# Will this change to a Trainium2 kernel pass its check?

The kernel runs 3 model parts in a row (fnetl, yuan, dsdec) on the 8 cores of one Trainium2 chip. It is written with Tile and Bass and kept as a source tree under src/, which a build step joins into one file. The check builds it, runs it in the instruction-level simulator with the race detector on, and compares the outputs with a reference. The source before the change passes.

## The change

~~~diff
--- a/src/common/arena.py
+++ b/src/common/arena.py
@@ -18,13 +18,13 @@
     def __init__(self, stages):
         self.stages = {s: i for i, s in enumerate(stages)}
         self.buffers, self.parts = {}, {}
-    def add(self, name, shape, first, last, dtype=BF16, parts=1):
+    def add(self, name, shape, first, last, dtype=BF16, parts=1, axis=1):
         assert name not in self.parts, name
         self.parts[name] = parts
         shape = list(shape)
         if parts > 1:
-            assert shape[1] % parts == 0
-            shape[1] //= parts
+            assert shape[axis] % parts == 0
+            shape[axis] //= parts
         for i in range(parts):
             one = f"{name}.{i}" if parts > 1 else name
             born = first[i] if isinstance(first, tuple) else first
@@ -56,6 +56,10 @@
             return self[name][:, k]
         per = self.plan.buffers[f"{name}.0"].shape[1]
         return self[f"{name}.{k // per}"][:, k % per]
+    def block(self, name, k, b, m):
+        width = self.plan.buffers[f"{name}.0"].shape[2]
+        lo = 256 * b % width + m
+        return self[f"{name}.{256 * b // width}"][:, k, lo : lo + 255 : 2]
     def bank(self, shape, dtype=F32, name="bank"):
         n = 1
         for s in shape[1:]:
--- a/src/common/places.py
+++ b/src/common/places.py
@@ -1,31 +1,33 @@
 PLACES = {
-    "d_rope": 0, "d_pdiag": 0, "d_mix": 0, "d_h4": 0, "d_part": 0, "y_rot": 256, "d_gc": 256, "vec_raw": 512,
-    "y_cos": 512, "d_x4": 768, "d_rope_vec": 1152, "y_wg.3": 1280, "d_hid": 2304, "y_tail": 2304, "d_y": 2304,
-    "y_rows": 6400, "d_yT": 6400, "f_all0": 6784, "y_hsend": 6784, "y_sta": 6784, "d_sq": 6784, "y_mixa": 7040,
-    "y_sqa": 7296, "d_wuv": 7552, "y_rsend": 9600, "y_wd.3": 9600, "f_cen": 10880, "f_w_up.1": 11904, "y_q": 13696,
-    "y_hid": 13696, "f_y": 14976, "f_sin_d.2": 16000, "f_hid": 16000, "y_res": 17536, "d_h": 17536, "d_wg.2": 17536,
-    "d_qn": 18304, "d_krraw": 18304, "d_krrow": 18368, "d_qr": 18432, "d_wuk": 18816, "y_pa": 18816, "y_stb": 19584,
-    "f_x.3": 20096, "y_pta": 20864, "d_wukT": 20864, "y_sin": 21120, "y_sin_rows": 22144, "d_rope_rows": 22400,
-    "y_mask": 22656, "y_cos_rest": 22912, "y_cos_rows": 23040, "y_xa": 23040, "y_wg.2": 23296, "ident": 28800,
-    "y_wu.1": 29056, "ones": 34560, "f_all1": 34816, "y_n": 34816, "y_mallb": 34816, "d_wo.1": 34816,
-    "y_partb": 34816, "f_part0": 36864, "d_wo.0": 38912, "f_x.4": 39936, "y_twice": 39936, "f_sin_t": 41984,
-    "d_lat.0": 43008, "f_cos_d.1": 43264, "d_wd.1": 44288, "f_mixed": 47360, "y_recvb": 48384, "f_cos_t": 49920,
-    "f_w_up.0": 51200, "y_xallb": 51200, "f_w_down.0": 55296, "d_pall": 57856, "y_wg.0": 59392, "f_cos_d.2": 64896,
-    "y_wd.0": 64896, "y_hall": 68992, "d_wq.1": 68992, "d_wg.0": 68992, "f_xT1": 74112, "d_newT": 74496,
-    "d_opart": 74496, "d_krT": 74560, "y_sin_rest": 74752, "d_turn": 74880, "d_qsend": 75136, "d_ctx": 75264,
-    "vec": 75712, "f_x.0": 75904, "y_stallb": 75904, "y_xb": 76928, "onesf": 77952, "f_w_down.1": 78464, "d_x": 78464,
-    "y_wd.2": 79232, "f_xT0": 82560, "power": 83328, "y_wk.0": 83392, "y_wd.4": 83392, "f_g_b": 87488,
-    "y_wd.1": 87488, "f_res": 89536, "vec_rows": 90944, "d_ctxall": 91584, "y_wu.2": 91968, "f_sin_d.3": 97472,
-    "f_part1": 97472, "parts_in": 97472, "f_x.1": 101568, "d_ql": 103616, "y_stalla": 104384, "y_wg.1": 104640,
-    "d_which": 110144, "y_wu.3": 110208, "y_wu.0": 115712, "f_cos_d.3": 121216, "d_lat.2": 121216, "d_wd.3": 121216,
-    "f_cos_d.0": 125312, "d_wd.0": 125312, "d_pnew": 129408, "f_x.2": 129600, "y_xalla": 129600, "y_wv.1": 131648,
-    "y_ptb": 131648, "y_h2a": 131648, "y_sqb": 131648, "d_rotT": 131648, "d_wu.1": 131648, "y_mixb": 133696,
-    "f_own": 135744, "y_v": 135744, "vec_blocks": 137792, "y_wq.1": 137984, "y_wd.5": 137984, "y_wo.1": 142080,
-    "d_latT.2": 142080, "d_wu.2": 142080, "y_wq.0": 146176, "d_pT": 147584, "d_wd.2": 147584, "d_qrp": 150272,
-    "d_new": 150464, "f_sin_d.1": 151488, "d_lat.1": 151488, "d_wd.5": 151680, "f_n": 155584, "f_sin_d.0": 157632,
-    "d_rotn": 159680, "d_wg.1": 159680, "f_recv1": 162752, "y_h": 162752, "d_wkv": 162752, "d_latT.1": 165184,
-    "d_wu.0": 165184, "y_wo.0": 168000, "d_wu.3": 170688, "f_recv0": 172096, "y_k": 172096, "d_latT.0": 173376,
-    "d_wd.4": 176192, "y_wk.1": 177344, "y_resin": 181440, "d_wq.0": 181568, "d_wg.3": 181568, "y_wv.0": 182720,
-    "f_turned": 186816, "d_qrecv": 187712, "y_malla": 188288, "d_p": 188288, "f_b_b": 188416,
+    "f_cos_d.0": 0, "d_lat.0": 0, "d_mix": 0, "d_pall": 0, "f_cos_d.1": 4096, "d_wd.0": 6144, "y_tail": 6144,
+    "d_y": 6144, "f_cos_d.2": 8192, "d_lat.1": 8192, "y_rows": 10240, "d_yT": 10240, "f_cos_d.3": 12288,
+    "d_wd.1": 12288, "f_sin_d.0": 16384, "d_lat.2": 16384, "d_wd.2": 18432, "f_sin_d.1": 20480, "f_recv0": 24576,
+    "y_xallb": 24576, "y_partb0": 24576, "y_partb1": 29312, "f_g_b": 29824, "f_xT0": 31872, "y_cos_rows": 32512,
+    "y_wg.0": 32768, "y_recvb0": 34048, "y_wg.1": 38272, "y_recvb1": 38784, "d_x4": 43520, "y_wg.2": 43776,
+    "d_h4": 45056, "d_part": 45056, "d_hid": 45824, "y_wg.3": 49280, "y_wu.0": 54784, "y_wu.1": 60288,
+    "y_wu.2": 65792, "y_wu.3": 71296, "f_recv1": 76800, "y_wd.0": 76800, "f_w_down.0": 82048, "f_cen": 82048,
+    "y_wd.1": 82944, "f_b_b": 86144, "f_xT1": 88192, "y_sin_rows": 88832, "y_hall": 89088, "y_wd.2": 89088,
+    "y_wq.0": 94208, "y_wd.3": 95232, "f_w_down.1": 98304, "y_n": 98304, "y_hsend": 100352, "parts_in": 101376,
+    "f_w_up.0": 102400, "f_part0": 102400, "vec_rows": 106496, "d_turn": 107008, "d_rope_rows": 107264,
+    "y_wq.1": 107520, "y_ptb": 107520, "d_latT.0": 107520, "d_pT": 107520, "d_wd.3": 107520, "d_pdiag": 109056,
+    "y_pta": 109568, "y_sqa": 109568, "y_wk.0": 111616, "d_wu.0": 113664, "f_w_up.1": 115712, "f_part1": 115712,
+    "y_mallb": 115712, "d_latT.1": 115712, "d_wu.1": 119168, "f_sin_d.2": 119808, "y_twice": 119808, "y_wo.0": 123904,
+    "d_latT.2": 123904, "d_wu.2": 124672, "y_wo.1": 128000, "d_opart": 130176, "d_ctx": 130944, "y_wk.1": 132096,
+    "d_wq.0": 132096, "d_wg.0": 132096, "y_wv.0": 136192, "d_wg.1": 137600, "d_wq.1": 138240, "y_wv.1": 140288,
+    "d_krrow": 143104, "d_newT": 143232, "d_krT": 143296, "d_krraw": 143360, "f_all0": 144384, "f_y": 144384,
+    "y_hid": 144384, "y_v": 146432, "d_rotn": 148224, "d_wg.2": 148224, "f_all1": 149504, "y_h": 151296,
+    "d_wkv": 151296, "d_wukT": 153728, "d_wg.3": 153728, "f_sin_d.3": 154624, "f_hid": 154624, "y_mixa": 155776,
+    "d_h": 155776, "y_sta": 156032, "y_malla": 156416, "d_qn": 156544, "d_qr": 156672, "d_wuk": 158464,
+    "y_pa": 158464, "f_cos_t": 158720, "y_sqb": 159232, "d_rotT": 159232, "d_wu.3": 159232, "y_cos_rest": 160000,
+    "y_sin_rest": 160128, "vec_raw": 160256, "d_rope_vec": 160384, "f_res": 160512, "y_res": 160512, "y_mixb": 161792,
+    "y_resin": 161920, "y_h2a": 162816, "f_x.0": 163200, "y_q": 163200, "y_cos": 164480, "f_x.1": 165248,
+    "d_wuv": 165376, "f_x.2": 167296, "y_xalla": 167424, "d_new": 169472, "f_x.3": 170496, "y_k": 170496,
+    "d_wo.0": 170496, "y_rsend": 171776, "f_x.4": 172544, "d_wo.1": 172544, "y_sin": 173056, "f_own": 174592,
+    "d_wo.2": 174592, "f_mixed": 176640, "d_wo.3": 176640, "y_stallb": 178688, "f_sin_t": 179200, "y_xb": 179712,
+    "y_mask": 180480, "d_ql": 180736, "onesf": 181504, "y_rot": 182016, "d_gc": 182016, "d_qsend": 183040,
+    "f_n": 183616, "d_x": 183616, "y_stb": 184384, "d_p": 184384, "f_turned": 185664, "d_sq": 186496,
+    "d_qrecv": 187264, "ident": 187840, "ones": 188096, "d_ctxall": 188352, "vec": 188736, "vec_blocks": 188928,
+    "d_rope": 189120, "y_xa": 189376, "y_stalla": 189632, "d_pnew": 189888, "d_qrp": 190080, "power": 190272,
+    "d_which": 190336,
 }
 
--- a/src/common/stream.py
+++ b/src/common/stream.py
@@ -1,14 +1,15 @@
 from src.common.base import P
 RING = 10
 class Load:
-    def __init__(self, name, src, dst, clear):
-        self.name, self.src, self.dst, self.clear = name, src, dst, clear
+    def __init__(self, name, pieces, clear):
+        self.name, self.pieces, self.clear = name, pieces, clear
 class Stream:
     def __init__(self, tc, arena):
         self.tc, self.nc, self.arena, self.queue, self.issued = tc, tc.nc, arena, [], 0
         self.ring = [tc.alloc_semaphore(f"stream_{i}") for i in range(RING)]
-    def add(self, name, src, dst=None, clear=None):
-        self.queue.append(Load(name, src, dst, clear))
+    def add(self, name, *pieces, clear=None):
+        pieces = [q if isinstance(q, tuple) else (q, lambda t: t[:]) for q in pieces]
+        self.queue.append(Load(name, pieces, clear))
     def mark(self, name):
         self.queue.append(name)
     def advance(self, stage):
@@ -26,18 +27,24 @@
         self.issued += 1
         if load.clear:
             self.nc.gpsimd.memset(load.clear(tile), 0.0)
-        with self.tc.tile_critical(name=f"load_{self.issued}", done={(sem, 16): [tile]}):
-            self.nc.sync.dma_start(out=load.dst(tile) if load.dst else tile[:], in_=load.src).then_inc(sem, 16)
+        with self.tc.tile_critical(name=f"load_{self.issued}", done={(sem, 16 * len(load.pieces)): [tile]}):
+            for src, dst in load.pieces:
+                self.nc.sync.dma_start(out=dst(tile), in_=src).then_inc(sem, 16)
 def by_block(s, ins, name, key, step):
     w = ins[key].rearrange("(b p m) n -> p b m n", p=P, m=2)
     for i in range(8 // step):
-        view = lambda t: t[:].rearrange("p (b m) n -> p b m n", m=2)
-        s.add(name if step == 8 else f"{name}.{i}", w[:, i * step : (i + 1) * step], view)
-def by_rows(s, ins, name, key, tiles):
+        pieces = [(w[:, i * step : (i + 1) * step, m, :], lambda t, m=m: t[:, m::2, :]) for m in range(2)]
+        s.add(name if step == 8 else f"{name}.{i}", *pieces)
+def by_columns(s, ins, name, key, tiles, parts):
     w = ins[key]
-    rows = w.shape[0]
-    for i in range(tiles):
-        n = min(P, rows - P * i)
-        clear = (lambda t, n=n: t[: P - n, :, :]) if n < P else None
-        s.add(f"{name}.{i}", w[P * i : P * i + n, :], lambda t, n=n: t[P - n :, 0, :], clear)
+    rows, width = w.shape[0], 2048 // parts
+    full = rows // P
+    for i in range(parts):
+        cols = slice(width * i, width * (i + 1))
+        pieces = [(w[: P * full, cols].rearrange("(k p) n -> p k n", p=P), lambda t: t[:, :full, :])]
+        clear, n = None, rows - P * full
+        if n:
+            pieces.append((w[P * full :, cols], lambda t, n=n: t[P - n :, full, :]))
+            clear = lambda t, n=n: t[: P - n, full, :]
+        s.add(f"{name}.{i}", *pieces, clear=clear)
 
--- a/src/dsdec/output.py
+++ b/src/dsdec/output.py
@@ -4,7 +4,6 @@
 from src.common.rows import to_rows
 from src.dsdec.config import B, CT, HEADS, HID, KT, T
 from src.dsdec.normed import rms_columns
-COLS = [slice(256 * (o // 2) + o % 2, 256 * (o // 2 + 1), 2) for o in range(KT)]
 def mix(tc, a):
     nc = tc.nc
     bank = a.bank((P, HEADS, T))
@@ -15,7 +14,7 @@
     nc.vector.tensor_copy(a["d_mix"][:], bank[:])
     part = a.bank((P, KT, T))
     for o in range(KT):
-        chain(nc, part[:, o, :], ((a.at("d_wo", h)[:, COLS[o]], a["d_mix"][:, h, :]) for h in range(HEADS)))
+        chain(nc, part[:, o, :], ((a.block("d_wo", h, o // 2, o % 2), a["d_mix"][:, h, :]) for h in range(HEADS)))
     nc.vector.tensor_copy(a["d_opart"][:], part[:])
 def gate_up(tc, a, pool, first, second):
     nc = tc.nc
@@ -34,7 +33,7 @@
     nc = tc.nc
     part = a.bank((P, KT, T))
     for o in range(KT):
-        chain(nc, part[:, o, :], ((a.at("d_wd", j)[:, COLS[o]], a["d_hid"][:, j, :]) for j in range(6)))
+        chain(nc, part[:, o, :], ((a.block("d_wd", j, o // 2, o % 2), a["d_hid"][:, j, :]) for j in range(6)))
     nc.vector.tensor_copy(a["d_part"][:], part[:])
 def final(tc, a, out):
     nc = tc.nc
--- a/src/dsdec/plan.py
+++ b/src/dsdec/plan.py
@@ -1,5 +1,5 @@
 from src.common.base import F32, MESH, P
-from src.common.stream import by_block, by_rows
+from src.common.stream import by_block, by_columns
 from src.dsdec.config import B, C, CT, D, HEADS, HIDC, KT, KVC, ROT, ROWS, S, SEND, ST, T
 SPEC = {
     "dsdec_w_q": (None, MESH),
@@ -24,10 +24,10 @@
     p.add("d_wq", (P, KT, HEADS * 192), "y_attn", "d_q", parts=2)
     p.add("d_wkv", (P, KT * KVC + P - KVC), "y_attn", "d_q")
     p.add("d_gc", (B, C), "y_attn", "d_kv")
-    p.add("d_wo", (P, HEADS, D), "d_in", "d_mix", parts=2)
+    p.add("d_wo", (P, HEADS, D), "d_in", "d_mix", parts=4, axis=2)
     p.add("d_wg", (P, KT, HIDC), ("d_kv", "d_kv", "d_attn", "d_attn"), "d_gu", parts=4)
     p.add("d_wu", (P, KT, HIDC), "d_ctx", "d_gu", parts=4)
-    p.add("d_wd", (P, 6, D), "d_mix", "d_down", parts=6)
+    p.add("d_wd", (P, 6, D), "d_mix", "d_down", parts=4, axis=2)
     p.add("d_rope", (P, P), "start", "d_kv")
     p.add("d_turn", (P, P), "start", "f_up")
     p.add("d_rope_rows", (2, 4, 32), "start", "f_up")
@@ -64,17 +64,17 @@
     p.add("d_y", (T, D), "d_out", "d_out")
 def cache_loads(s, ins):
     for b in range(B):
-        s.add(f"d_lat.{b}", ins["dsdec_lat_past"][b].rearrange("(p t) c -> p t c", p=P), lambda x: x[:, 0])
-    s.add("d_rotn", ins["dsdec_rot_past"].rearrange("b (p t) c -> p b t c", p=P))
+        s.add(f"d_lat.{b}", (ins["dsdec_lat_past"][b].rearrange("(t p) c -> p t c", p=P), lambda x: x[:, 0]))
+    s.add("d_rotn", *[(ins["dsdec_rot_past"][b].rearrange("(t p) c -> p t c", p=P), lambda x, b=b: x[:, b]) for b in range(B)])
     s.add("d_wuk", ins["dsdec_w_uk"].rearrange("(p k) h e -> p k h e", p=P))
     s.add("d_wuv", ins["dsdec_w_uv"].rearrange("(p k) h e -> p k h e", p=P))
 def weights(s, ins):
     by_block(s, ins, "d_wq", "dsdec_w_q", 4)
     w = ins["dsdec_w_kv"].rearrange("(b p m) n -> p b (m n)", p=P, m=2)
-    s.add("d_wkv", w, lambda t: t[:, : KT * KVC].rearrange("p (b x) -> p b x", b=8), lambda t: t[:, KT * KVC :])
+    s.add("d_wkv", (w, lambda t: t[:, : KT * KVC].rearrange("p (b x) -> p b x", b=8)), clear=lambda t: t[:, KT * KVC :])
     s.add("d_gc", ins["dsdec_g_c"].rearrange("(o d) -> o d", o=1).to_broadcast([B, C]))
-    by_rows(s, ins, "d_wo", "dsdec_w_o", 2)
+    by_columns(s, ins, "d_wo", "dsdec_w_o", 2, 4)
     by_block(s, ins, "d_wg", "dsdec_w_gate", 2)
     by_block(s, ins, "d_wu", "dsdec_w_up", 2)
-    by_rows(s, ins, "d_wd", "dsdec_w_down", 6)
+    by_columns(s, ins, "d_wd", "dsdec_w_down", 6, 4)
 
--- a/src/schedule.py
+++ b/src/schedule.py
@@ -14,7 +14,6 @@
 from src.fnetl.config import CHUNKS
 from src.yuan import attend, enter, finish as yfinish, mlp as ymlp, oproj, qkv, tables
 from src.yuan import plan as yplan
-from src.yuan.mlp import SLOTS
 STAGES = ("start", "f_dft", "f_up", "f_down", "f_out", "y_qkv", "y_attn", "y_o", "y_gu", "y_down",
           "d_in", "d_q", "d_kv", "d_attn", "d_ctx", "d_mix", "d_gu", "d_down", "b_rows", "d_out", "end")
 GATHER, TO_EACH = "repeat", "rearrange"
@@ -81,16 +80,23 @@
         ex.wait(3)
         ex.wait(4)
         ymlp.scale_input(tc, a, pool, "b")
-    mlp = [project, scale] + [lambda j=j: ymlp.gate_up_b(tc, a, pool, j) for j in range(6)]
-    return Filler(mlp + [lambda r=r, m=m: ymlp.down_b(tc, a, r, m) for r, m in SLOTS])
+    mlp, banks = [project, scale], {}
+    for j in range(6):
+        mlp += [lambda j=j: ymlp.gate_b(tc, a, banks, j), lambda j=j: ymlp.up_b(tc, a, pool, banks, j)]
+    return Filler(mlp + [lambda r=r, m=m: ymlp.down_b(tc, a, r, m) for m in range(2) for r in range(8)])
+def bulk_send(a, ex, m):
+    ex.send(m, a[f"y_recvb{m}"][:], a[f"y_partb{m}"][:], TO_EACH, "R p S t -> S p R t")
 def bulk_rows(tc, a, ex, y1, outs):
-    part = a["y_partb"][:].rearrange("p s m t -> p s (m t)")
-    ex.send(0, a["y_recvb"][:].rearrange("p r m t -> p r (m t)"), part, TO_EACH, "R p S x -> S p R x")
+    nc = tc.nc
+    bulk_send(a, ex, 1)
     yfinish.tail(tc, a, outs[1])
-    ex.wait(0)
-    yfinish.rows(tc, a)
-    ex.send(1, y1.rearrange("r p t c -> r p (t c)"), a["y_rows"][:].rearrange("p t c -> p (t c)"), GATHER, "R p x -> S R p x")
-    ex.wait(1)
+    banks = yfinish.own(nc, a)
+    for m in range(2):
+        ex.wait(m)
+        yfinish.add(nc, a, banks, m)
+    yfinish.rows(nc, a, banks)
+    ex.send(2, y1.rearrange("r p t c -> r p (t c)"), a["y_rows"][:].rearrange("p t c -> p (t c)"), GATHER, "R p x -> S R p x")
+    ex.wait(2)
     yfinish.store(tc, y1, outs[1])
 def last_tokens(tc, a, s, ex, pool, cached, mlp):
     nc = tc.nc
@@ -128,8 +134,8 @@
     query.run(tc, a, lambda: cached.take(2))
     ex.send(7, a["d_qrecv"][:], a["d_qsend"][:], TO_EACH, "R p S x -> S p R x")
     cached.rest()
+    mlp.take(1)
     s.advance("d_q")
-    mlp.take(2)
     ex.wait(7)
     dattend.gather_queries(nc, a)
     newkey.rows(tc, a, pool)
@@ -140,29 +146,31 @@
     dattend.scores(nc, a, banks, 1024)
     s.advance("d_kv")
     normalized(nc, pool, banks, ROWS, SCALE)
-    mlp.take(1)
+    mlp.take(3)
     s.advance("d_attn")
     dattend.context(nc, a)
     flat = a["d_ctx"][:].rearrange("p s k h -> p s (k h)")
     ex.send(8, a["d_ctxall"][:].rearrange("p r k h -> p r (k h)"), flat, TO_EACH, "R p S x -> S p R x")
     s.advance("d_ctx")
-    mlp.take(2)
+    mlp.take(3)
     ex.wait(8)
     output.mix(tc, a)
     ex.send(9, a["parts_in"][:], a["d_opart"][:], GATHER, "R p k t -> S p R k t")
-    mlp.take(2)
+    mlp.take(6)
     s.advance("d_mix")
     ex.wait(9)
 def ends(tc, a, s, ex, pool, mlp, y1, outs):
-    output.gate_up(tc, a, pool, lambda: mlp.take(6), lambda: mlp.take(2))
+    output.gate_up(tc, a, pool, lambda: mlp.take(4), lambda: mlp.take(2))
     s.advance("d_gu")
     output.down(tc, a)
-    ex.send(2, a["d_pall"][:], a["d_part"][:], GATHER, "R p k t -> S p R k t")
+    ex.send(3, a["d_pall"][:], a["d_part"][:], GATHER, "R p k t -> S p R k t")
+    mlp.take(len(mlp.pieces) - 8)
+    bulk_send(a, ex, 0)
     mlp.rest()
     s.advance("d_down")
     bulk_rows(tc, a, ex, y1, outs)
     s.advance("b_rows")
-    ex.wait(2)
+    ex.wait(3)
     output.final(tc, a, outs[2])
 def load_order(s, ins):
     fplan.loads(s, ins)
@@ -170,10 +178,10 @@
     s.mark("x1")
     fplan.late_loads(s, ins)
     yplan.attention_weights(s, ins)
+    s.mark("parts")
     yplan.gate_weights(s, ins)
-    s.mark("parts")
+    s.mark("y0")
     yplan.up_weights(s, ins)
-    s.mark("y0")
     yplan.down_weights(s, ins)
     dplan.cache_loads(s, ins)
     dplan.weights(s, ins)
@@ -204,6 +212,6 @@
             last_tokens(tc, a, s, ex, pool, cached, mlp)
             nc.sync.dma_start(out=outs[0][:, :], in_=y0[:, :])
             dsdec(tc, a, s, ex, pool, cached, mlp)
-        with exchange(tc, [a["y_recvb"][:], y1.rearrange("r p t c -> r p (t c)"), a["d_pall"][:]], 3) as ex, tc.manual_schedule(engines=ENGINES):
+        with exchange(tc, [a["y_recvb0"][:], a["y_recvb1"][:], y1.rearrange("r p t c -> r p (t c)"), a["d_pall"][:]], 4) as ex, tc.manual_schedule(engines=ENGINES):
             ends(tc, a, s, ex, pool, mlp, y1, outs)
 
--- a/src/yuan/finish.py
+++ b/src/yuan/finish.py
@@ -3,15 +3,18 @@
 from src.common.rows import to_rows
 from src.yuan.config import BULK, NEXT
 PIECES = ((0, P), (P, P), (2 * P, BULK - 2 * P))
-def rows(tc, a):
-    nc = tc.nc
+def own(nc, a):
+    banks = [a.bank((P, 2, P)) for _ in PIECES]
+    for t, ((lo, n), bank) in enumerate(zip(PIECES, banks)):
+        x = a["y_xb"][:, :, lo : lo + n] if t < 2 else a["y_xa"][:, :, :n]
+        weave(nc, [(bank[:n, m, :], x[:, m, :], a["ident"][:], m == 0) for m in range(2)])
+    return banks
+def add(nc, a, banks, m):
+    for (lo, n), bank in zip(PIECES, banks):
+        weave(nc, [(bank[:n, m, :], a[f"y_recvb{m}"][:, r, lo : lo + n], a["ident"][:], False) for r in range(8)])
+def rows(nc, a, banks):
     nc.gpsimd.memset(a["y_rows"][:, 2, :], 0.0)
-    for t, (lo, n) in enumerate(PIECES):
-        bank = a.bank((P, 2, P))
-        x = a["y_xb"][:, :, lo : lo + n] if t < 2 else a["y_xa"][:, :, :n]
-        steps = [(bank[:n, m, :], x[:, m, :], a["ident"][:], m == 0) for m in range(2)]
-        steps += [(bank[:n, m, :], a["y_recvb"][:, r, m, lo : lo + n], a["ident"][:], False) for m in range(2) for r in range(8)]
-        weave(nc, steps)
+    for t, ((_, n), bank) in enumerate(zip(PIECES, banks)):
         out = a["y_rows"][:n, t, :].rearrange("t (p m) -> t m p", m=2)
         (nc.vector.tensor_copy if t % 2 else nc.scalar.copy)(out, bank[:n, :, :])
 def store(tc, gathered, out):
--- a/src/yuan/mlp.py
+++ b/src/yuan/mlp.py
@@ -28,24 +28,25 @@
         for bank, w in zip(banks, ("y_wg", "y_wu")):
             products(nc, a, w, bank[:, j, :], "a", j)
     silu_times(nc, pool, a["y_hid"][:, :, 256:], banks[0][:], banks[1][:], "y_a")
-def gate_up_b(tc, a, pool, j):
+def gate_b(tc, a, banks, j):
+    banks[j] = [a.bank((P, 256)) for _ in range(2)]
+    products(tc.nc, a, "y_wg", banks[j][0][:], "b", j)
+def up_b(tc, a, pool, banks, j):
     nc = tc.nc
-    banks = [a.bank((P, 256)) for _ in range(2)]
-    for bank, w in zip(banks, ("y_wg", "y_wu")):
-        products(nc, a, w, bank[:], "b", j)
-    silu_times(nc, pool, a["y_hid"][:, j, :256], banks[0][:], banks[1][:], "y_b")
+    products(nc, a, "y_wu", banks[j][1][:], "b", j)
+    silu_times(nc, pool, a["y_hid"][:, j, :256], banks[j][0][:], banks[j][1][:], "y_b")
 def down_a(tc, a):
     nc = tc.nc
     bank = a.bank((P, KT, T - BULK))
     for b in range(8):
         for m in range(2):
-            pairs = [(a.at("y_wd", j)[:, 256 * b + m : 256 * (b + 1) : 2], a["y_hid"][:, j, BULK:]) for j in range(6)]
+            pairs = [(a.block("y_wd", j, b, m), a["y_hid"][:, j, BULK:]) for j in range(6)]
             chain(nc, bank[:, 2 * b + m, :], pairs)
     nc.vector.tensor_copy(a["y_pa"][:], bank[:])
 def down_b(tc, a, r, m):
     nc = tc.nc
     b = block_of(r)
     bank = a.bank((P, BULK))
-    chain(nc, bank[:], ((a.at("y_wd", j)[:, 256 * b + m : 256 * (b + 1) : 2], a["y_hid"][:, j, :BULK]) for j in range(6)))
-    (nc.vector.tensor_copy if m else nc.scalar.copy)(a["y_partb"][:, r, m, :], bank[:])
+    chain(nc, bank[:], ((a.block("y_wd", j, b, m), a["y_hid"][:, j, :BULK]) for j in range(6)))
+    (nc.vector.tensor_copy if r % 2 else nc.scalar.copy)(a[f"y_partb{m}"][:, r, :], bank[:])
 
--- a/src/yuan/plan.py
+++ b/src/yuan/plan.py
@@ -1,5 +1,5 @@
 from src.common.base import BLOCK_AXES, F32, MESH, P
-from src.common.stream import by_block, by_rows
+from src.common.stream import by_block, by_columns
 from src.yuan.config import BULK, D, HEADS, HIDC, KT, NEXT, T, TOK
 SPEC = {
     "yuan_w_q": (None, MESH),
@@ -16,7 +16,7 @@
     p.add("y_wo", (P, KT, 256), "start", "y_down", parts=2)
     p.add("y_wg", (P, KT, HIDC), "start", "d_mix", parts=4)
     p.add("y_wu", (P, KT, HIDC), "start", "d_mix", parts=4)
-    p.add("y_wd", (P, 6, D), ("y_qkv",) * 3 + ("y_attn",) * 3, "d_down", parts=6)
+    p.add("y_wd", (P, 6, D), ("y_qkv",) * 2 + ("y_attn",) * 2, "d_down", parts=4, axis=2)
     for n in ("y_cos", "y_sin"):
         p.add(f"{n}_rows", (P, 2, 64), "start", "f_up")
         p.add(f"{n}_rest", (64, 64), "start", "f_up")
@@ -51,10 +51,11 @@
     p.add("y_stalla", (8, 64), "y_qkv", "d_mix", F32)
     p.add("y_stallb", (8, 256), "y_qkv", "d_mix", F32)
     p.add("parts_in", (P, 8, KT, NEXT), "y_qkv", "d_gu")
-    p.add("y_recvb", (P, 8, 2, BULK), "d_gu", "b_rows")
     p.add("y_hid", (P, 6, T), "y_gu", "d_down")
     p.add("y_pa", (P, KT, NEXT), "y_down", "d_q")
-    p.add("y_partb", (P, 8, 2, BULK), "d_gu", "d_out")
+    for m in range(2):
+        p.add(f"y_recvb{m}", (P, 8, BULK), "d_gu", "b_rows")
+        p.add(f"y_partb{m}", (P, 8, BULK), "d_gu", "d_out")
     p.add("y_rows", (P, 3, 256), "b_rows", "b_rows")
     p.add("y_tail", (NEXT, D), "b_rows", "b_rows")
 def loads(s, ins):
@@ -74,5 +75,5 @@
 def up_weights(s, ins):
     by_block(s, ins, "y_wu", "yuan_w_up", 2)
 def down_weights(s, ins):
-    by_rows(s, ins, "y_wd", "yuan_w_down", 6)
+    by_columns(s, ins, "y_wd", "yuan_w_down", 6, 4)
 
~~~

## Review

The change moves arena offsets, splits stream loads into pieces and splits the bulk exchange in two. The first question is how src/schedule.py orders the marks and exchanges today.

~~~text
$ cat -n src/schedule.py | sed -n '1,80p'
1	from concourse import bass
2	from src.common import consts
3	from src.common.arena import Arena, Plan, Scratch
4	from src.common.base import BF16, ENGINES
5	from src.common.exchange import exchange
6	from src.common.ordering import Filler
7	from src.common.softmax import normalized
8	from src.common.stream import Stream
9	from src.dsdec import attend as dattend, cache, newkey, output, query, tables as dtables
10	from src.dsdec import plan as dplan
11	from src.dsdec.config import ROWS, SCALE
12	from src.fnetl import dft, finish as ffinish, mlp as fmlp
13	from src.fnetl import plan as fplan
14	from src.fnetl.config import CHUNKS
15	from src.yuan import attend, enter, finish as yfinish, mlp as ymlp, oproj, qkv, tables
16	from src.yuan import plan as yplan
17	from src.yuan.mlp import SLOTS
18	STAGES = ("start", "f_dft", "f_up", "f_down", "f_out", "y_qkv", "y_attn", "y_o", "y_gu", "y_down",
19	          "d_in", "d_q", "d_kv", "d_attn", "d_ctx", "d_mix", "d_gu", "d_down", "b_rows", "d_out", "end")
20	GATHER, TO_EACH = "repeat", "rearrange"
21	def make_plan():
22	    p = Plan(STAGES)
23	    consts.plan(p, "start", "end")
24	    fplan.buffers(p)
25	    yplan.buffers(p)
26	    dplan.buffers(p)
27	    p.place()
28	    return p
29	def gated_waits(s, ex, first, mark, ap, stage):
30	    def last():
31	        ex.wait(first + CHUNKS - 1)
32	        s.gate(mark, ap, stage)
33	    return [lambda c=c: ex.wait(first + c) for c in range(CHUNKS - 1)] + [last]
34	def fnetl(tc, a, s, pool, ins, y0):
35	    nc = tc.nc
36	    outs_of = [a[f"f_all{c}"][:] for c in range(CHUNKS)] + [fmlp.received(a, c) for c in range(CHUNKS)]
37	    outs_of += [a["y_hall"][:], a["y_resin"][:], y0[:, :]]
38	    with exchange(tc, outs_of, len(outs_of)) as ex:
39	        dft.turn_tables(nc, a)
40	        dft.mix_positions(nc, a)
41	        halves = dft.mix_features(nc, a)
42	        consts.widen(tc, a)
43	        dft.norm(nc, a, pool, halves)
44	        for c in range(CHUNKS):
45	            dft.turn_norm(nc, a, c)
46	            ex.send(c, a[f"f_all{c}"][:], a[f"f_xT{c}"][:], GATHER, "R p k t -> S p R k t")
47	        dft.residual(nc, a)
48	        s.advance("f_dft")
49	        consts.turn_blocks(tc, a)
50	        tables.masks(tc, a)
51	        dtables.build(tc, a)
52	        tables.ropes(tc, a)
53	        fmlp.up(tc, a, gated_waits(s, ex, 0, "x1", a[f"f_all{CHUNKS - 1}"][:], "f_dft"))
54	        s.advance("f_up")
55	        for c in range(CHUNKS):
56	            fmlp.down(tc, a, c)
57	            flat = a[f"f_part{c}"][:].rearrange("p s k t -> p s (k t)")
58	            ex.send(CHUNKS + c, fmlp.received(a, c), flat, TO_EACH, "R p S x -> S p R x")
59	        s.advance("f_down")
60	        for k in range(8):
61	            qkv.fold(tc, a, "y_wq", k)
62	        ffinish.run(tc, a, pool, gated_waits(s, ex, CHUNKS, "parts", fmlp.received(a, CHUNKS - 1), "f_down"))
63	        enter.scaled(tc, a, pool)
64	        ex.send(4, a["y_hall"][:], a["y_hsend"][:], GATHER, "R p k t -> S p R k t")
65	        enter.residual(tc, a)
66	        ex.send(5, a["y_resin"][:].rearrange("p r m t -> p r (m t)"), a["y_rsend"][:].rearrange("p s d m t -> p (s d) (m t)"), TO_EACH, "R p S x -> S p R x")
67	        for w in "kv":
68	            for k in range(8):
69	                qkv.fold(tc, a, f"y_w{w}", k)
70	        ex.send(6, y0[:, :], a["f_y"][:], GATHER, "R p d -> S (R p) d")
71	        for i in (4, 5, 6):
72	            ex.wait(i)
73	    s.gate("y0", a["y_hall"][:], "f_out")
74	def mlp_pieces(tc, a, ex, pool):
75	    def project():
76	        ex.wait(2)
77	        oproj.run(tc, a, "b")
78	        ex.send(3, a["y_xallb"][:], a["y_xb"][:], GATHER, "R p m t -> S p R m t")
79	        ex.send(4, a["y_stallb"][:], a["y_stb"][:], GATHER, "R p t -> S (R p) t")
80	    def scale():
~~~

This part asks where the filler pieces, the sends and the stream advances stand after line 80, so that piece counts can be added up later.

~~~text
$ cat -n src/schedule.py | sed -n '81,160p'
81	        ex.wait(3)
82	        ex.wait(4)
83	        ymlp.scale_input(tc, a, pool, "b")
84	    mlp = [project, scale] + [lambda j=j: ymlp.gate_up_b(tc, a, pool, j) for j in range(6)]
85	    return Filler(mlp + [lambda r=r, m=m: ymlp.down_b(tc, a, r, m) for r, m in SLOTS])
86	def bulk_rows(tc, a, ex, y1, outs):
87	    part = a["y_partb"][:].rearrange("p s m t -> p s (m t)")
88	    ex.send(0, a["y_recvb"][:].rearrange("p r m t -> p r (m t)"), part, TO_EACH, "R p S x -> S p R x")
89	    yfinish.tail(tc, a, outs[1])
90	    ex.wait(0)
91	    yfinish.rows(tc, a)
92	    ex.send(1, y1.rearrange("r p t c -> r p (t c)"), a["y_rows"][:].rearrange("p t c -> p (t c)"), GATHER, "R p x -> S R p x")
93	    ex.wait(1)
94	    yfinish.store(tc, y1, outs[1])
95	def last_tokens(tc, a, s, ex, pool, cached, mlp):
96	    nc = tc.nc
97	    bulk = attend.Bulk(nc, a, pool)
98	    attention = Filler(bulk.pieces())
99	    bank = attend.last_scores(nc, a)
100	    bulk.scores(0)
101	    attend.last_mix(nc, a, attend.last_weights(nc, a, pool, bank))
102	    ex.send(0, a["y_malla"][:], a["y_mixa"][:], GATHER, "R p m t -> S p R m t")
103	    attention.take(3)
104	    s.advance("y_attn")
105	    ex.wait(0)
106	    oproj.run(tc, a, "a")
107	    ex.send(1, a["y_xalla"][:], a["y_xa"][:], GATHER, "R p m t -> S p R m t")
108	    ex.send(5, a["y_stalla"][:], a["y_sta"][:], GATHER, "R p t -> S (R p) t")
109	    attention.rest()
110	    ex.send(2, a["y_mallb"][:], a["y_mixb"][:], GATHER, "R p m t -> S p R m t")
111	    s.advance("y_o")
112	    ex.wait(1)
113	    ex.wait(5)
114	    ymlp.scale_input(tc, a, pool, "a")
115	    ymlp.gate_up_a(tc, a, pool)
116	    cached.take(2)
117	    s.advance("y_gu")
118	    ymlp.down_a(tc, a)
119	    ex.send(6, a["parts_in"][:], a["y_pa"][:], GATHER, "R p k t -> S p R k t")
120	    mlp.take(1)
121	    cached.take(3)
122	    s.advance("y_down")
123	    ex.wait(6)
124	def dsdec(tc, a, s, ex, pool, cached, mlp):
125	    nc = tc.nc
126	    query.enter(tc, a, pool, lambda: cached.take(4))
127	    s.advance("d_in")
128	    query.run(tc, a, lambda: cached.take(2))
129	    ex.send(7, a["d_qrecv"][:], a["d_qsend"][:], TO_EACH, "R p S x -> S p R x")
130	    cached.rest()
131	    s.advance("d_q")
132	    mlp.take(2)
133	    ex.wait(7)
134	    dattend.gather_queries(nc, a)
135	    newkey.rows(tc, a, pool)
136	    banks = []
137	    for lo in (0, 512):
138	        dattend.scores(nc, a, banks, lo)
139	    newkey.columns(tc, a)
140	    dattend.scores(nc, a, banks, 1024)
141	    s.advance("d_kv")
142	    normalized(nc, pool, banks, ROWS, SCALE)
143	    mlp.take(1)
144	    s.advance("d_attn")
145	    dattend.context(nc, a)
146	    flat = a["d_ctx"][:].rearrange("p s k h -> p s (k h)")
147	    ex.send(8, a["d_ctxall"][:].rearrange("p r k h -> p r (k h)"), flat, TO_EACH, "R p S x -> S p R x")
148	    s.advance("d_ctx")
149	    mlp.take(2)
150	    ex.wait(8)
151	    output.mix(tc, a)
152	    ex.send(9, a["parts_in"][:], a["d_opart"][:], GATHER, "R p k t -> S p R k t")
153	    mlp.take(2)
154	    s.advance("d_mix")
155	    ex.wait(9)
156	def ends(tc, a, s, ex, pool, mlp, y1, outs):
157	    output.gate_up(tc, a, pool, lambda: mlp.take(6), lambda: mlp.take(2))
158	    s.advance("d_gu")
159	    output.down(tc, a)
160	    ex.send(2, a["d_pall"][:], a["d_part"][:], GATHER, "R p k t -> S p R k t")
~~~

The stream class is changed by the patch. The question is how advance and issue choose a load, which semaphore of the ring is used, and what checks that a tile place is free.

~~~text
$ cat -n src/common/stream.py | sed -n '1,50p'
1	from src.common.base import P
2	RING = 10
3	class Load:
4	    def __init__(self, name, src, dst, clear):
5	        self.name, self.src, self.dst, self.clear = name, src, dst, clear
6	class Stream:
7	    def __init__(self, tc, arena):
8	        self.tc, self.nc, self.arena, self.queue, self.issued = tc, tc.nc, arena, [], 0
9	        self.ring = [tc.alloc_semaphore(f"stream_{i}") for i in range(RING)]
10	    def add(self, name, src, dst=None, clear=None):
11	        self.queue.append(Load(name, src, dst, clear))
12	    def mark(self, name):
13	        self.queue.append(name)
14	    def advance(self, stage):
15	        self.now = -1 if stage is None else self.arena.plan.stages[stage]
16	        while self.queue and not isinstance(self.queue[0], str) and self.arena.plan.free_after(self.queue[0].name) <= self.now:
17	            self.issue(self.queue.pop(0))
18	    def gate(self, name, ap, stage):
19	        assert self.queue[0] == name, self.queue[0]
20	        self.queue.pop(0)
21	        self.nc.sync.keepalive_nop([self.nc.sync.lower_ap(ap)])
22	        self.advance(stage)
23	    def issue(self, load):
24	        tile = self.arena[load.name]
25	        sem = self.ring[self.issued % RING]
26	        self.issued += 1
27	        if load.clear:
28	            self.nc.gpsimd.memset(load.clear(tile), 0.0)
29	        with self.tc.tile_critical(name=f"load_{self.issued}", done={(sem, 16): [tile]}):
30	            self.nc.sync.dma_start(out=load.dst(tile) if load.dst else tile[:], in_=load.src).then_inc(sem, 16)
31	def by_block(s, ins, name, key, step):
32	    w = ins[key].rearrange("(b p m) n -> p b m n", p=P, m=2)
33	    for i in range(8 // step):
34	        view = lambda t: t[:].rearrange("p (b m) n -> p b m n", m=2)
35	        s.add(name if step == 8 else f"{name}.{i}", w[:, i * step : (i + 1) * step], view)
36	def by_rows(s, ins, name, key, tiles):
37	    w = ins[key]
38	    rows = w.shape[0]
39	    for i in range(tiles):
40	        n = min(P, rows - P * i)
41	        clear = (lambda t, n=n: t[: P - n, :, :]) if n < P else None
42	        s.add(f"{name}.{i}", w[P * i : P * i + n, :], lambda t, n=n: t[P - n :, 0, :], clear)
~~~

The arena gains an axis argument and a block method. The question is how the arena turns PLACES into tiles, what it asserts on overlaps, and how bank allocates PSUM.

~~~text
$ cat -n src/common/arena.py | sed -n '1,80p'
1	from src.common.base import BF16, F32, P
2	from src.common.places import PLACES
3	SBUF_BYTES = 188 * 1024
4	BANK_BYTES = 2048
5	BANKS = 8
6	def size_of(dtype):
7	    return 4 if dtype == F32 else 2
8	class Buffer:
9	    def __init__(self, name, shape, dtype, first, last):
10	        self.name, self.shape, self.dtype, self.first, self.last, self.at = name, list(shape), dtype, first, last, None
11	        n = size_of(dtype)
12	        for s in self.shape[1:]:
13	            n *= s
14	        self.bytes = (n + 63) // 64 * 64
15	    def meets(self, other):
16	        return self.first <= other.last and other.first <= self.last
17	class Plan:
18	    def __init__(self, stages):
19	        self.stages = {s: i for i, s in enumerate(stages)}
20	        self.buffers, self.parts = {}, {}
21	    def add(self, name, shape, first, last, dtype=BF16, parts=1):
22	        assert name not in self.parts, name
23	        self.parts[name] = parts
24	        shape = list(shape)
25	        if parts > 1:
26	            assert shape[1] % parts == 0
27	            shape[1] //= parts
28	        for i in range(parts):
29	            one = f"{name}.{i}" if parts > 1 else name
30	            born = first[i] if isinstance(first, tuple) else first
31	            self.buffers[one] = Buffer(one, shape, dtype, self.stages[born], self.stages[last])
32	    def place(self):
33	        buffers = list(self.buffers.values())
34	        assert PLACES.keys() == self.buffers.keys(), sorted(PLACES.keys() ^ self.buffers.keys())
35	        for b in buffers:
36	            b.at = PLACES[b.name]
37	            assert b.at + b.bytes <= SBUF_BYTES, f"{b.name} ends at {b.at + b.bytes}"
38	        for i, b in enumerate(buffers):
39	            for o in buffers[:i]:
40	                assert not (b.meets(o) and b.at < o.at + o.bytes and o.at < b.at + b.bytes), f"{b.name} and {o.name} collide"
41	    def free_after(self, name):
42	        b = self.buffers[name]
43	        older = [o.last for o in self.buffers.values() if o is not b and o.at < b.at + b.bytes and b.at < o.at + o.bytes and o.last < b.first]
44	        return max(older, default=-1)
45	class Arena:
46	    def __init__(self, tc, plan, sbuf, psum):
47	        self.tc, self.plan, self.sbuf, self.psum, self.tiles = tc, plan, sbuf, psum, {}
48	    def __getitem__(self, name):
49	        if name not in self.tiles:
50	            b = self.plan.buffers[name]
51	            self.tiles[name] = self.sbuf.tile(b.shape, b.dtype, name=name, offset=b.at)
52	        return self.tiles[name]
53	    def at(self, name, k):
54	        parts = self.plan.parts[name]
55	        if parts == 1:
56	            return self[name][:, k]
57	        per = self.plan.buffers[f"{name}.0"].shape[1]
58	        return self[f"{name}.{k // per}"][:, k % per]
59	    def bank(self, shape, dtype=F32, name="bank"):
60	        n = 1
61	        for s in shape[1:]:
62	            n *= s
63	        assert n * size_of(dtype) <= BANK_BYTES and shape[0] <= P
64	        return self.psum.tile(list(shape), dtype, name=name, tag="bank")
65	class Scratch:
66	    def __init__(self, small, work):
67	        self.small, self.work = small, work
68	    def tile(self, shape, dtype, name):
69	        n = size_of(dtype)
70	        for s in shape[1:]:
71	            n *= s
72	        return (self.work if n > 1024 else self.small).tile(shape, dtype, name=name)
~~~

At each advance, loads issue in queue order while the older buffers on their bytes have ended and no mark stands in front, and a ring of 10 semaphores is reused; place asserts against collisions. The hazards named so far are ring semaphore reuse, buffers sharing bytes, and PSUM banks held by split pieces. This part asks how the Yuan plan bounds its buffers and orders its loads.

~~~text
$ cat -n src/yuan/plan.py | sed -n '1,80p'
1	from src.common.base import BLOCK_AXES, F32, MESH, P
2	from src.common.stream import by_block, by_rows
3	from src.yuan.config import BULK, D, HEADS, HIDC, KT, NEXT, T, TOK
4	SPEC = {
5	    "yuan_w_q": (None, MESH),
6	    "yuan_w_k": (None, MESH),
7	    "yuan_w_v": (None, MESH),
8	    "yuan_w_o": (None, BLOCK_AXES),
9	    "yuan_w_gate": (None, MESH),
10	    "yuan_w_up": (None, MESH),
11	    "yuan_w_down": (MESH, None),
12	}
13	def buffers(p):
14	    for w in "qkv":
15	        p.add(f"y_w{w}", (P, KT, HEADS * P), "start", "y_qkv", parts=2)
16	    p.add("y_wo", (P, KT, 256), "start", "y_down", parts=2)
17	    p.add("y_wg", (P, KT, HIDC), "start", "d_mix", parts=4)
18	    p.add("y_wu", (P, KT, HIDC), "start", "d_mix", parts=4)
19	    p.add("y_wd", (P, 6, D), ("y_qkv",) * 3 + ("y_attn",) * 3, "d_down", parts=6)
20	    for n in ("y_cos", "y_sin"):
21	        p.add(f"{n}_rows", (P, 2, 64), "start", "f_up")
22	        p.add(f"{n}_rest", (64, 64), "start", "f_up")
23	        p.add(n, (P, T), "f_up", "y_qkv")
24	    p.add("y_twice", (P, 3, 2, 64), "f_up", "f_up")
25	    p.add("y_rot", (P, P), "start", "y_qkv")
26	    p.add("y_mask", (P, P), "start", "y_o")
27	    p.add("y_n", (80, 1024), "f_out", "f_out")
28	    p.add("y_hsend", (P, 8, TOK), "f_out", "y_qkv")
29	    p.add("y_rsend", (P, 4, 2, 2, TOK), "f_out", "y_qkv")
30	    p.add("y_hall", (P, 8, 8, TOK), "f_dft", "y_qkv")
31	    p.add("y_resin", (P, 8, 2, TOK), "f_dft", "y_qkv")
32	    p.add("y_res", (P, 2, T), "y_qkv", "y_down")
33	    p.add("y_h", (P, 8, T), "y_qkv", "y_qkv")
34	    p.add("y_q", (P, HEADS, T), "y_qkv", "y_o")
35	    p.add("y_k", (P, HEADS, T), "y_qkv", "y_o")
36	    p.add("y_v", (P, 3, HEADS * P), "y_qkv", "y_o")
37	    p.add("y_pta", (P, 3, P), "y_attn", "y_attn")
38	    p.add("y_ptb", (P, HEADS, 2, 256), "y_attn", "y_o")
39	    p.add("y_mixa", (P, HEADS, 64), "y_attn", "y_gu")
40	    p.add("y_mixb", (P, HEADS, 256), "y_attn", "y_down")
41	    for g, n in (("a", 64), ("b", 256)):
42	        stage = {"a": "y_o", "b": "y_down"}[g]
43	        p.add(f"y_x{g}", (P, 2, n), stage, "b_rows")
44	        p.add(f"y_sq{g}", (P, 2, n), stage, stage)
45	        p.add(f"y_st{g}", (1, n), stage, {"a": "y_down", "b": "d_kv"}[g], F32)
46	    p.add("y_h2a", (P, 8, 2, 64), "y_gu", "y_gu")
47	    p.add("y_malla", (P, 8, HEADS, 64), "y_qkv", "y_down")
48	    p.add("y_mallb", (P, 8, HEADS, 256), "y_qkv", "y_down")
49	    p.add("y_xalla", (P, 8, 2, 64), "y_qkv", "d_mix")
50	    p.add("y_xallb", (P, 8, 2, 256), "y_qkv", "d_mix")
51	    p.add("y_stalla", (8, 64), "y_qkv", "d_mix", F32)
52	    p.add("y_stallb", (8, 256), "y_qkv", "d_mix", F32)
53	    p.add("parts_in", (P, 8, KT, NEXT), "y_qkv", "d_gu")
54	    p.add("y_recvb", (P, 8, 2, BULK), "d_gu", "b_rows")
55	    p.add("y_hid", (P, 6, T), "y_gu", "d_down")
56	    p.add("y_pa", (P, KT, NEXT), "y_down", "d_q")
57	    p.add("y_partb", (P, 8, 2, BULK), "d_gu", "d_out")
58	    p.add("y_rows", (P, 3, 256), "b_rows", "b_rows")
59	    p.add("y_tail", (NEXT, D), "b_rows", "b_rows")
60	def loads(s, ins):
61	    for name, key in (("y_cos", "yuan_cos"), ("y_sin", "yuan_sin")):
62	        s.add(f"{name}_rows", ins[key][:256, :].rearrange("(t p) e -> p t e", p=P))
63	        s.add(f"{name}_rest", ins[key][256:, :])
64	def attention_weights(s, ins):
65	    for w in "qkv":
66	        src = ins[f"yuan_w_{w}"].rearrange("(h p k) n -> p h k n", h=2, p=P)
67	        for h in range(2):
68	            s.add(f"y_w{w}.{h}", src[:, h])
69	    src = ins["yuan_w_o"].rearrange("(k p) n -> p k n", p=P)
70	    for h in range(2):
71	        s.add(f"y_wo.{h}", src[:, 8 * h : 8 * h + 8])
72	def gate_weights(s, ins):
73	    by_block(s, ins, "y_wg", "yuan_w_gate", 2)
74	def up_weights(s, ins):
75	    by_block(s, ins, "y_wu", "yuan_w_up", 2)
76	def down_weights(s, ins):
77	    by_rows(s, ins, "y_wd", "yuan_w_down", 6)
~~~

The position order of the past cache changes in the dsdec plan. This part asks what shapes and stages the dsdec buffers have and in which order they load.

~~~text
$ cat -n src/dsdec/plan.py | sed -n '1,80p'
1	from src.common.base import F32, MESH, P
2	from src.common.stream import by_block, by_rows
3	from src.dsdec.config import B, C, CT, D, HEADS, HIDC, KT, KVC, ROT, ROWS, S, SEND, ST, T
4	SPEC = {
5	    "dsdec_w_q": (None, MESH),
6	    "dsdec_w_kv": (None, MESH),
7	    "dsdec_lat_past": (MESH, None, None),
8	    "dsdec_rot_past": (MESH, None, None),
9	    "dsdec_w_uk": (None, MESH, None),
10	    "dsdec_w_uv": (None, MESH, None),
11	    "dsdec_w_o": (MESH, None),
12	    "dsdec_w_gate": (None, MESH),
13	    "dsdec_w_up": (None, MESH),
14	    "dsdec_w_down": (MESH, None),
15	}
16	def buffers(p):
17	    p.add("d_lat", (P, B, ST, C), "f_up", "d_ctx", parts=B)
18	    p.add("d_latT", (P, B, CT, S), ("y_gu", "d_in", "d_q"), "d_attn", parts=B)
19	    p.add("d_rotn", (P, B, ST, ROT), "f_out", "d_q")
20	    p.add("d_rotT", (ROT, B, S), "d_q", "d_attn")
21	    p.add("d_wuk", (P, CT, HEADS, P), "f_out", "y_gu")
22	    p.add("d_wukT", (P, HEADS, C), "y_gu", "d_q")
23	    p.add("d_wuv", (P, CT, HEADS, P), "f_out", "d_mix")
24	    p.add("d_wq", (P, KT, HEADS * 192), "y_attn", "d_q", parts=2)
25	    p.add("d_wkv", (P, KT * KVC + P - KVC), "y_attn", "d_q")
26	    p.add("d_gc", (B, C), "y_attn", "d_kv")
27	    p.add("d_wo", (P, HEADS, D), "d_in", "d_mix", parts=2)
28	    p.add("d_wg", (P, KT, HIDC), ("d_kv", "d_kv", "d_attn", "d_attn"), "d_gu", parts=4)
29	    p.add("d_wu", (P, KT, HIDC), "d_ctx", "d_gu", parts=4)
30	    p.add("d_wd", (P, 6, D), "d_mix", "d_down", parts=6)
31	    p.add("d_rope", (P, P), "start", "d_kv")
32	    p.add("d_turn", (P, P), "start", "f_up")
33	    p.add("d_rope_rows", (2, 4, 32), "start", "f_up")
34	    p.add("d_rope_vec", (P, 2), "start", "f_up", F32)
35	    p.add("d_x", (P, KT, T), "d_in", "b_rows")
36	    p.add("d_sq", (P, KT, T), "d_in", "d_gu")
37	    p.add("d_h", (P, KT, T), "d_in", "d_kv")
38	    p.add("d_qn", (P, HEADS, T), "d_q", "d_q")
39	    p.add("d_qr", (P, T), "d_q", "d_q")
40	    p.add("d_qsend", (P, 8, SEND), "start", "d_attn")
41	    p.add("d_qrecv", (P, 8, SEND), "y_qkv", "d_attn")
42	    p.add("d_krrow", (B, ROT), "d_kv", "d_kv")
43	    p.add("d_newT", (P, CT, B), "d_kv", "d_attn")
44	    p.add("d_new", (P, C), "start", "d_ctx")
45	    p.add("d_krT", (ROT, B), "d_kv", "d_attn")
46	    p.add("d_krraw", (ROT, B), "d_kv", "d_kv")
47	    p.add("d_ql", (P, B, CT, 32), "start", "d_attn")
48	    p.add("d_qrp", (ROT, B, 32), "start", "d_attn")
49	    p.add("d_p", (ROWS, S + 1), "d_attn", "d_ctx")
50	    p.add("d_pT", (P, ST, ROWS), "d_ctx", "d_ctx")
51	    p.add("d_pdiag", (ROWS, ROWS), "d_ctx", "d_ctx")
52	    p.add("d_pnew", (P, ROWS), "start", "d_ctx")
53	    p.add("d_which", (ROWS, B), "start", "d_ctx")
54	    p.add("d_ctx", (P, 8, CT * B, 2), "d_ctx", "d_gu")
55	    p.add("d_ctxall", (P, 8, CT * B, 2), "y_qkv", "d_mix")
56	    p.add("d_mix", (P, HEADS, T), "d_mix", "d_mix")
57	    p.add("d_opart", (P, KT, T), "d_mix", "d_down")
58	    p.add("d_x4", (P, KT, T), "d_gu", "d_out", F32)
59	    p.add("d_h4", (P, KT, T), "d_gu", "d_gu")
60	    p.add("d_hid", (P, 6, T), "d_gu", "d_down")
61	    p.add("d_part", (P, KT, T), "d_down", "d_out")
62	    p.add("d_pall", (P, 8, KT, T), "d_gu", "d_out")
63	    p.add("d_yT", (P, KT, T), "d_out", "d_out")
64	    p.add("d_y", (T, D), "d_out", "d_out")
65	def cache_loads(s, ins):
66	    for b in range(B):
67	        s.add(f"d_lat.{b}", ins["dsdec_lat_past"][b].rearrange("(p t) c -> p t c", p=P), lambda x: x[:, 0])
68	    s.add("d_rotn", ins["dsdec_rot_past"].rearrange("b (p t) c -> p b t c", p=P))
69	    s.add("d_wuk", ins["dsdec_w_uk"].rearrange("(p k) h e -> p k h e", p=P))
70	    s.add("d_wuv", ins["dsdec_w_uv"].rearrange("(p k) h e -> p k h e", p=P))
71	def weights(s, ins):
72	    by_block(s, ins, "d_wq", "dsdec_w_q", 4)
73	    w = ins["dsdec_w_kv"].rearrange("(b p m) n -> p b (m n)", p=P, m=2)
74	    s.add("d_wkv", w, lambda t: t[:, : KT * KVC].rearrange("p (b x) -> p b x", b=8), lambda t: t[:, KT * KVC :])
75	    s.add("d_gc", ins["dsdec_g_c"].rearrange("(o d) -> o d", o=1).to_broadcast([B, C]))
76	    by_rows(s, ins, "d_wo", "dsdec_w_o", 2)
77	    by_block(s, ins, "d_wg", "dsdec_w_gate", 2)
78	    by_block(s, ins, "d_wu", "dsdec_w_up", 2)
79	    by_rows(s, ins, "d_wd", "dsdec_w_down", 6)
~~~

The past cache is now read as (t p) instead of (p t). This part asks how src/dsdec/attend.py pairs positions between scores, mask and context.

~~~text
$ cat -n src/dsdec/attend.py | sed -n '1,80p'
1	from src.common.base import ALU, BF16, P
2	from src.common.pe import chain, flip, weave
3	from src.common.softmax import normalized
4	from src.dsdec.config import B, CT, HEADS, QCOLS, ROT, ROWS, S, SCALE, ST
5	def gather_queries(nc, a):
6	    n = CT * HEADS * B
7	    for b in range(B):
8	        out = a["d_ql"][:, b, :, :16].rearrange("p c (r h) -> p r c h", h=2)
9	        nc.vector.tensor_copy(out, a["d_qrecv"][:, :, :n].rearrange("p r (c h b) -> p r c h b", c=CT, b=B)[:, :, :, :, b])
10	        out = a["d_qrp"][:, b, :16].rearrange("p (r h) -> p r h", h=2)
11	        nc.scalar.copy(out, a["d_qrecv"][:ROT, :, n:QCOLS].rearrange("p r (h b) -> p r h b", b=B)[:, :, :, b])
12	def score_steps(a, bank, lo, n):
13	    for i in range(CT + 1):
14	        for b in range(B):
15	            if i < CT:
16	                query, keys = a["d_ql"][:, b, i, :], a.at("d_latT", b)[:, i, lo : lo + n] if n > 1 else a["d_newT"][:, i, b : b + 1]
17	            else:
18	                query, keys = a["d_qrp"][:, b, :], a["d_rotT"][:, b, lo : lo + n] if n > 1 else a["d_krT"][:, b : b + 1]
19	            yield bank[32 * b : 32 * b + 32, :], query, keys, i == 0
20	def scores(nc, a, banks, lo):
21	    n = min(512, S + 1 - lo)
22	    bank = a.bank((ROWS, n))
23	    weave(nc, score_steps(a, bank, lo, n))
24	    banks.append((a["d_p"][:, lo : lo + n], bank[:]))
25	def context(nc, a):
26	    turned = a.bank((P, ST, ROWS), BF16)
27	    for t in range(ST):
28	        flip(nc, turned[:, t, :], a["d_p"][:, t * P : (t + 1) * P], a["ident"][:ROWS, :ROWS])
29	    nc.vector.tensor_scalar(a["d_pdiag"][:], a["ident"][:ROWS, :ROWS], a["d_p"][:, S : S + 1], None, ALU.mult)
30	    nc.vector.tensor_copy(a["d_pT"][:], turned[:])
31	    last = a.bank((B, ROWS))
32	    chain(nc, last[:], [(a["d_which"][:], a["d_pdiag"][:])])
33	    nc.scalar.copy(a["d_pnew"][:B, :], last[:])
34	    bank = a.bank((P, CT, B, 16))
35	    for b in range(B):
36	        for c in range(CT):
37	            pairs = [(a.at("d_lat", b)[:, t, c::CT], a["d_pT"][:, t, 32 * b : 32 * b + 16]) for t in range(ST)]
38	            pairs.append((a["d_new"][:, c::CT], a["d_pnew"][:, 32 * b : 32 * b + 16]))
39	            chain(nc, bank[:, c, b, :], pairs)
40	    nc.vector.tensor_copy(a["d_ctx"][:], bank[:].rearrange("p c b (s h) -> p s (c b) h", h=2))
~~~

The same position order reaches the cached latent and rotary parts. This part asks how src/dsdec/cache.py turns them and whether any position table is applied.

~~~text
$ cat -n src/dsdec/cache.py | sed -n '1,80p'
1	from src.common.base import BF16, P
2	from src.common.pe import flip
3	from src.dsdec.config import B, CT, HEADS, ROT, ST
4	def latents(tc, a, b, c):
5	    nc = tc.nc
6	    bank = a.bank((P, ST, P), BF16)
7	    for t in range(ST):
8	        flip(nc, bank[:, t, :], a.at("d_lat", b)[:, t, c::CT], a["ident"][:])
9	    out = a.at("d_latT", b)[:, c, :].rearrange("p (t s) -> p t s", t=ST)
10	    (nc.vector.tensor_copy if c % 2 else nc.scalar.copy)(out, bank[:])
11	def ropes(tc, a, b):
12	    nc = tc.nc
13	    bank = a.bank((ROT, ST, P), BF16)
14	    for t in range(ST):
15	        flip(nc, bank[:, t, :], a["d_rotn"][:, b, t, :], a["ident"][:])
16	    nc.vector.tensor_copy(a["d_rotT"][:, b, :].rearrange("p (t s) -> p t s", t=ST), bank[:])
17	def up_keys(tc, a):
18	    nc = tc.nc
19	    bank = a.bank((P, HEADS, CT, P), BF16)
20	    for h in range(HEADS):
21	        for c in range(CT):
22	            flip(nc, bank[:, h, c, :], a["d_wuk"][:, c, h, :], a["ident"][:])
23	    nc.scalar.copy(a["d_wukT"][:].rearrange("p h (c e) -> p h c e", c=CT), bank[:])
24	def pieces(tc, a):
25	    out = [lambda: up_keys(tc, a)] + [lambda b=b, c=c: latents(tc, a, b, c) for b in range(B) for c in range(CT)]
26	    return out + [lambda b=b: ropes(tc, a, b) for b in range(B)]
~~~

Scores and context both index positions by the same (t, p) pair and no past mask or rope appears, so the cache reorder closes. The filler counts decide when the eight m=0 down pieces are done. This part asks whether Filler pops its pieces, since the new code takes the length of mlp.pieces minus 8.

~~~text
$ cat -n src/common/ordering.py | sed -n '1,40p'
1	class Filler:
2	    def __init__(self, pieces=()):
3	        self.pieces = list(pieces)
4	    def add(self, *pieces):
5	        self.pieces += pieces
6	    def take(self, n):
7	        for _ in range(min(n, len(self.pieces))):
8	            self.pieces.pop(0)()
9	    def rest(self):
10	        self.take(len(self.pieces))
~~~

The bulk banks are now accumulated over three separate weave calls. This part asks how chain and weave set the start and stop flags of matmuls.

~~~text
$ cat -n src/common/pe.py | sed -n '1,60p'
1	def chain(nc, out, pairs, first=True, last=True):
2	    pairs = list(pairs)
3	    for i, (lhsT, rhs) in enumerate(pairs):
4	        nc.tensor.matmul(out, lhsT=lhsT, rhs=rhs, start=first and i == 0, stop=last and i == len(pairs) - 1)
5	def weave(nc, steps):
6	    for out, lhsT, rhs, opens in steps:
7	        nc.tensor.matmul(out, lhsT=lhsT, rhs=rhs, start=opens, stop=True, skip_group_check=True)
8	def flip(nc, out, block, ident):
9	    nc.tensor.transpose(out, block, ident)
~~~

The ring semaphore now takes 16 increments per piece, so 32 or more for a load of several pieces. The docs may state how a critical section counts its semaphore. This search asks which doc lines describe tile_critical, done and DMA semaphore reuse.

~~~text
$ grep -rnE 'tile_critical|done=|same semaphore|in flight|outstanding' docs
(library or docs, not printed)
~~~

Filler pops its pieces, 2 + 12 + 16 in number, so six plus the computed two give the eight m=0 downs; weave already skips the group check. The doc search pointed to lines 118 to 172 of 02-tile.md: may sections with done share a ring semaphore?

~~~text
$ cat -n docs/trainium-docs/programming-models/02-tile.md | sed -n '112,176p'
(library or docs, not printed)
~~~

For a semaphore listed in done=, 02-tile.md lets an increment wait until the count of the previous section is complete, increments from other cores excepted. The ring's come from this core's own loads, so ring reuse with 32 or 48 is ordered. The offsets show no overlap of lifetimes. How the detector treats interleaved writes was not shown and stays open. Does the changed kernel pass?

## Verdict

1. The change moves most arena offsets (d_mix stays at 0), cuts y_wd, d_wd and d_wo by columns, uses several DMAs for some loads, traces the bulk gates and ups as separate pieces and the bulk downs m by m, splits the bulk exchange by m, and moves two load marks.
2. Memory: Plan.place asserts collisions. Worked cases: y_recvb1 38784+4736=43520 meets d_x4; y_partb0 lies on y_xallb, last in d_mix; d_wd.3 on d_pT, last in d_ctx. The pieces before d_mix number 1+1+3+3+6=14, so gates and ups finish before that advance.
3. Ring: by line 157 of 02-tile.md an increment of a semaphore listed in done= is held back till the section before has its full count, and line 174 excepts increments from other cores, which the ring does not take; done lists the full 16 per piece, so partial counts release nothing.
4. Sends: Filler pops; 4+2 plus 10-8=2 gives eight m=0 downs before send 0, and the rest before send 1. The four sends use separate indices, with the waits after their sends.
5. PSUM: gate_b makes two bank tiles, for the gate and the up, and at most those of one j are held over three context banks, below eight; own holds three banks after tail. weave skips the group check and opens only at m=0.
6. Values: latents, ropes, scores and context share (t, p) positions; block() selects the same columns; in every column part of y_wd and d_wd, the partitions of the sixth row block that receive no weights are cleared.
7. Heaviest and still open: interleaved m::2 DMA writes without an order inside a section. Their bytes are disjoint, so a race is unlikely.

Forecast: passes.

## The check

~~~text
tile_stack_fnetl_yuan_dsdec.py: 38 modules, 1423 lines
Relative error of output 0 in the simulator: 3.906e-03
Relative error of output 1 in the simulator: 7.314e-03
Relative error of output 2 in the simulator: 7.977e-03
1 passed
~~~

## What the pass rests on

The check passed on all three outputs; the race detector raised nothing on the interleaved pieces. This patch keeps both DMAs of a load but lists only 16 as the finished value: does the check then report the count as a race, or does the build refuse it?

Stream.issue lists 16 times the number of pieces as the value at which a tile is finished. Loads such as y_wg.0 now come as two DMAs of 16 increments each on one ring semaphore. With 16 listed, a reader may start after 16 of the 32 increments, which the two DMAs in flight can fill between them, so neither half need have landed. The kernel should fail with a semaphore race, or with a data race between a load and a matmul that reads its tile.

~~~diff
--- a/src/common/stream.py
+++ b/src/common/stream.py
@@ -27,7 +27,7 @@
         self.issued += 1
         if load.clear:
             self.nc.gpsimd.memset(load.clear(tile), 0.0)
-        with self.tc.tile_critical(name=f"load_{self.issued}", done={(sem, 16 * len(load.pieces)): [tile]}):
+        with self.tc.tile_critical(name=f"load_{self.issued}", done={(sem, 16): [tile]}):
             for src, dst in load.pieces:
                 self.nc.sync.dma_start(out=dst(tile), in_=src).then_inc(sem, 16)
 def by_block(s, ins, name, key, step):
~~~

The build likely accepts the smaller value, and the race detector likely stops the run with SemaphoreRace on a stream semaphore, since increments of two DMAs can meet one wait for 16.

~~~text
tile_stack_fnetl_yuan_dsdec.py: 38 modules, 1423 lines
E   AssertionError: tile_critical(done=...) (traced at src/common/stream.py:30): the body adds 32 to Sem104 (stream_3), but done= lists 16
1 failed
~~~

## Why

In src/common/stream.py, Stream.issue starts one DMA per piece, each adding 16 to a ring semaphore, and lists 16 * len(load.pieces) in done=, so the listed value equals what the body adds. The changed kernel passed with this count. The try changed only the listed value to 16, and it was refused: the body adds 32 to Sem104 (stream_3), but done= lists 16. The runs do not isolate the new offsets, the moved marks or the split bulk sends.

The try slipped where it expected the build to accept 16 and the race detector to stop the run; an AssertionError on the count came instead, so the try shows no race.

To carry away: in these runs, the kernel whose loads listed the sum of their DMAs' increments passed, and the one that listed 16 against 32 was refused.

Read before the verdict: src/schedule.py:1-80, src/schedule.py:81-160, src/common/stream.py:1-50, src/common/arena.py:1-80, src/yuan/plan.py:1-80, src/dsdec/plan.py:1-80, src/dsdec/attend.py:1-80, src/dsdec/cache.py:1-80, src/common/ordering.py:1-40, src/common/pe.py:1-60, docs/trainium-docs/programming-models/02-tile.md:112-176.
